# Will this change to a Trainium2 kernel pass its check?

The kernel runs 3 model parts in a row (amd135, samvit, qwen05) on the 8 cores of one Trainium2 chip. It is written with Tile and Bass and kept as a source tree under src/, which a build step joins into one file. The check builds it, runs it in the instruction-level simulator with the race detector on, and compares the outputs with a reference. The source before the change passes.

## The change

~~~diff
--- a/src/amd135/attention.py
+++ b/src/amd135/attention.py
@@ -8,7 +8,6 @@
 BY_ACT = (1, 2, 4, 7, 10)
 BLOCKS = (3, 2, 1, 0)
 UNITS = [(j, i) for j in BLOCKS for i in range(MINE)]
-FIRST, EACH = 5, 1
 TURNS = {"score": 2, "lower": 3, "rise": 2, "turn": 2, "leave": 2}
 class Causal(Chain):
     def __init__(self, env, l):
@@ -52,12 +51,7 @@
     def rise(self, u):
         n = self.keys(u)
         return softmax.exponentials(self.env, self.low[u % 3][:, :n], self.col(u, 0), self.probs[u % 2][:, :n], self.col(u, 1))
-    def bridge(self, u, n):
-        out = self.psP[u % 2][:].rearrange("p b k -> p (b k)").bitcast(F32)
-        for _ in range(n):
-            self.env.pe.matmul(out, self.env.consts.ident[:], self.v[:, :4, :P], start=True, stop=True)
     def turn(self, u):
-        self.bridge(u, EACH)
         for b in range(key_blocks(UNITS[u][0])):
             m = self.env.pe.transpose(self.psP[u % 2][:, b, :], self.probs[u % 2][:, b * P : (b + 1) * P], self.env.consts.ident[:])
         return m
@@ -80,7 +74,6 @@
         self.finished[j] = ("dve", self.flow.mark("dve", m))
     def order(self):
         self.score_pair(0)
-        self.bridge(0, FIRST)
         self.go("lower", 0), self.go("lower", 1)
         self.go("score", 2)
         self.go("lower", 2)
--- a/src/amd135/ffn.py
+++ b/src/amd135/ffn.py
@@ -9,11 +9,12 @@
     hT, st = [a[f"{pre}h{i}T"] for i in range(2)], [a[f"{pre}fst{i}"] for i in range(2)]
     hidT = [a[f"{pre}hid{i}T"] for i in range(2)]
     xm = a[pre + "xm"]
+    norm.rms_squares(env, xm, a[pre + "junk"], st[OWN])
     norm.rms_features(env, pre + "psT", xm, hT[OWN], lambda c: env.columns["am"].col("g_m", l * CHUNKS + c), (4, 5))
     ffn.share(talk, "hT", hT[OWN][:], hT[OTHER][:])
+    norm.rms_scale(env, st[OWN], EPS)
+    ffn.share(talk, "st", st[OWN][:, 0:2], st[OTHER][:, 0:2])
     env.residual.settle()
-    norm.rms_scale(env, xm[:], a[pre + "junk"][:], st[OWN], EPS)
-    ffn.share(talk, "st", st[OWN][:, 0:2], st[OTHER][:, 0:2])
     env.stream.hold(hT[OTHER][:, 0, :])
     env.stream.open(window)
     weights = lambda g: [env.stream.get(f"{pre}w_{n}{g}") for n in ("gate", "up")]
--- a/src/amd135/qkv.py
+++ b/src/amd135/qkv.py
@@ -3,6 +3,7 @@
 from src.common import norm
 from src.common.env import ACT, BF16, CORES, F32, P
 from src.common.matmul import project
+from src.common.order import copy_on
 from src.common.routes import PAIR, QUAD
 def run(env, l, talk, window, meanwhile):
     a, pre = env.arena, f"a{l}."
@@ -12,17 +13,18 @@
     env.stream.open(window, first)
     env.residual.settle()
     meanwhile()
-    scale = norm.rms_scale(env, xb[:], a[pre + "junk"][:], a[pre + "stats"], EPS)
-    _scaled(env, l, "q", _project(env, l, "q", hT, 0), scale)
-    _turned(env, l, "q")
-    _scaled(env, l, "k", _project(env, l, "k", hT, 2), scale)
-    _transposed(env, l, "q", 6, a[pre + "qTs"])
-    talk.send("q", lambda r: _query_moves(r, qT, a[pre + "qTs"]), QUAD)
-    _turned(env, l, "k")
-    _scaled(env, l, "v", _project(env, l, "v", hT, 4), scale)
+    norm.rms_squares(env, xb, a[pre + "junk"], a[pre + "stats"])
+    scale = norm.rms_scale(env, a[pre + "stats"], EPS)
+    ps = {n: _project(env, l, n, hT, bank) for n, bank in (("q", 0), ("k", 2), ("v", 4))}
+    for n in "qk":
+        _scaled(env, l, n, ps[n], scale)
+        _turned(env, l, n)
+    _scaled(env, l, "v", ps["v"], scale)
     vs, n = a[pre + "v.sb"], MINE * E
     talk.send("v", lambda r: [(to, v[:, r, :], vs[:, n * (to // 2) : n * (to // 2 + 1)]) for to in range(CORES)])
-    _transposed(env, l, "k", 7, a[pre + "kTs"])
+    _transposed(env, l, "q", (6, 0), a[pre + "qTs"])
+    talk.send("q", lambda r: _query_moves(r, qT, a[pre + "qTs"]), QUAD)
+    _transposed(env, l, "k", (7, 1), a[pre + "kTs"])
     talk.send("k", lambda r: [(to, kT[:, r], a[pre + "kTs"][:, to // 2]) for to in range(CORES)])
     talk.wait("q", 4 * QUAD, [qT[:]])
     talk.wait("k", CORES * PAIR, [kT[:]])
@@ -42,12 +44,13 @@
     a, pre = env.arena, f"a{l}.{n}"
     heads = lambda t: t[:].rearrange("p (h e) -> p h e", e=E)
     rope.turn(env, heads(a[pre + ".sb"]), a["a.cos"], a["a.sin"], heads(a[pre + ".t1"]), heads(a[pre + ".t2"]), heads(a[pre + ".rot"]))
-def _transposed(env, l, n, bank, sent):
+def _transposed(env, l, n, banks, sent):
     rot = env.arena[f"a{l}.{n}.rot"]
-    ps = env.arena.banks(f"a{l}.{n}.psT", bank, [P, 4, 2, P], BF16)
-    for h in range(HEADS):
-        w, i = divmod(h, MINE)
-        for part, slot in places(i):
-            env.pe.transpose(ps[part, w, slot, :], rot[:, h * E : (h + 1) * E], env.consts.ident[:])
-    env.dve.tensor_copy(out=sent[:], in_=ps[:])
+    for i, (bank, engine) in enumerate(zip(banks, ("act", "dve"))):
+        ps = env.arena.banks(f"a{l}.{n}.psT", bank, [P, 2, 2, P], BF16)
+        for h in range(HEADS // 2 * i, HEADS // 2 * (i + 1)):
+            w, k = divmod(h, MINE)
+            for part, slot in places(k):
+                env.pe.transpose(ps[part, w % 2, slot, :], rot[:, h * E : (h + 1) * E], env.consts.ident[:])
+        copy_on(env, engine, sent[:, 2 * i : 2 * i + 2], ps[:])
 
--- a/src/common/norm.py
+++ b/src/common/norm.py
@@ -1,10 +1,14 @@
 from src.common.env import ACT, ALU
+from src.common.matmul import column_groups
 from src.common.root import inverse_root
 from src.common.transpose import transpose_affine
 def rms_features(env, name, xb, hT, gain, banks):
     return transpose_affine(env, name, banks, xb, hT, gain, None, xb.shape[1] // 128)
-def rms_scale(env, xb, junk, stats, eps):
-    env.act.activation(junk, xb, ACT.Square, scale=xb.shape[1] ** -0.5, accum_out=stats[:, 0:1])
+def rms_squares(env, xb, junk, stats):
+    for i, (lo, hi) in enumerate(column_groups(xb.shape[1])):
+        env.act.activation(junk[:, lo:hi], xb[:, lo:hi], ACT.Square, scale=xb.shape[1] ** -0.5, accum_out=stats[:, 2 + i : 3 + i])
+def rms_scale(env, stats, eps):
+    env.dve.tensor_tensor(out=stats[:, 0:1], in0=stats[:, 2:3], in1=stats[:, 3:4], op=ALU.add)
     inverse_root(env, stats[:, 1:2], stats[:, 0:1], eps)
     return stats[:, 1:2]
 def ln_features(env, pre, x, gain, bias, eps, banks):
~~~

## Review

The change touches attention.py, ffn.py, qkv.py and norm.py. Which files make up src/, and how many lines does each have?

~~~text
$ wc -l src/*
    1 src/NAME
  115 src/amd135/attention.py
   17 src/amd135/config.py
   25 src/amd135/ffn.py
   11 src/amd135/loads.py
   13 src/amd135/merge.py
   50 src/amd135/plan.py
   52 src/amd135/qkv.py
   16 src/amd135/rope.py
   25 src/amd135/setup.py
  206 src/build.py
   36 src/common/activate.py
   56 src/common/arena.py
   28 src/common/chain.py
   28 src/common/columns.py
   25 src/common/consts.py
   21 src/common/env.py
   59 src/common/exchange.py
   17 src/common/ffn.py
   23 src/common/flow.py
    9 src/common/handover.py
   58 src/common/hidden.py
   18 src/common/matmul.py
   20 src/common/norm.py
   10 src/common/order.py
   17 src/common/residual.py
   21 src/common/root.py
   37 src/common/routes.py
   13 src/common/softmax.py
   70 src/common/stream.py
   25 src/common/transpose.py
   16 src/main.py
   76 src/qwen05/attention.py
   17 src/qwen05/config.py
   28 src/qwen05/ffn.py
   32 src/qwen05/inputs.py
   18 src/qwen05/loads.py
   15 src/qwen05/merge.py
   20 src/qwen05/output.py
   47 src/qwen05/plan.py
   31 src/qwen05/qkv.py
   59 src/qwen05/setup.py
   76 src/samvit/attention.py
   10 src/samvit/config.py
   23 src/samvit/ffn.py
   17 src/samvit/loads.py
   17 src/samvit/merge.py
   39 src/samvit/plan.py
   34 src/samvit/qkv.py
   38 src/samvit/setup.py
   99 src/schedule.py
   15 src/windows.py
 1849 total
~~~

The listing shows src/amd135/qkv.py with 52 lines. In which order does the old code issue projections, scaling, rotation, transposes and sends, and which banks do the projections take?

~~~text
$ cat -n src/amd135/qkv.py | sed -n '1,52p'
1	from src.amd135.config import CHUNKS, D, E, EPS, HEADS, MINE, SETS, places
2	from src.amd135 import rope
3	from src.common import norm
4	from src.common.env import ACT, BF16, CORES, F32, P
5	from src.common.matmul import project
6	from src.common.routes import PAIR, QUAD
7	def run(env, l, talk, window, meanwhile):
8	    a, pre = env.arena, f"a{l}."
9	    kT, v, qT = a[pre + "kT"], a[pre + "v"], a[pre + "qT"]
10	    xb, hT = a[pre + "xb"], a[pre + "hT"]
11	    first = norm.rms_features(env, pre + "psT", xb, hT, lambda c: env.columns["a"].col("g_a", l * CHUNKS + c), (6, 7))
12	    env.stream.open(window, first)
13	    env.residual.settle()
14	    meanwhile()
15	    scale = norm.rms_scale(env, xb[:], a[pre + "junk"][:], a[pre + "stats"], EPS)
16	    _scaled(env, l, "q", _project(env, l, "q", hT, 0), scale)
17	    _turned(env, l, "q")
18	    _scaled(env, l, "k", _project(env, l, "k", hT, 2), scale)
19	    _transposed(env, l, "q", 6, a[pre + "qTs"])
20	    talk.send("q", lambda r: _query_moves(r, qT, a[pre + "qTs"]), QUAD)
21	    _turned(env, l, "k")
22	    _scaled(env, l, "v", _project(env, l, "v", hT, 4), scale)
23	    vs, n = a[pre + "v.sb"], MINE * E
24	    talk.send("v", lambda r: [(to, v[:, r, :], vs[:, n * (to // 2) : n * (to // 2 + 1)]) for to in range(CORES)])
25	    _transposed(env, l, "k", 7, a[pre + "kTs"])
26	    talk.send("k", lambda r: [(to, kT[:, r], a[pre + "kTs"][:, to // 2]) for to in range(CORES)])
27	    talk.wait("q", 4 * QUAD, [qT[:]])
28	    talk.wait("k", CORES * PAIR, [kT[:]])
29	    talk.wait("v", CORES * PAIR, [v[:]])
30	def _query_moves(rank, qT, sent):
31	    parity = 0 if rank in SETS[0] else 1
32	    j = SETS[parity].index(rank)
33	    return [(2 * w + parity, qT[:, j], sent[:, w]) for w in range(4)]
34	def _project(env, l, n, hT, bank):
35	    ps = env.arena.banks(f"a{l}.ps_{n}", bank, [P, D], F32)
36	    project(env, ps, hT, [env.stream.get(f"a{l}.w_{n}")])
37	    env.stream.free(f"a{l}.w_{n}")
38	    return ps
39	def _scaled(env, l, n, ps, scale):
40	    env.act.activation(env.arena[f"a{l}.{n}.sb"][:], ps[:], ACT.Copy, scale=scale)
41	def _turned(env, l, n):
42	    a, pre = env.arena, f"a{l}.{n}"
43	    heads = lambda t: t[:].rearrange("p (h e) -> p h e", e=E)
44	    rope.turn(env, heads(a[pre + ".sb"]), a["a.cos"], a["a.sin"], heads(a[pre + ".t1"]), heads(a[pre + ".t2"]), heads(a[pre + ".rot"]))
45	def _transposed(env, l, n, bank, sent):
46	    rot = env.arena[f"a{l}.{n}.rot"]
47	    ps = env.arena.banks(f"a{l}.{n}.psT", bank, [P, 4, 2, P], BF16)
48	    for h in range(HEADS):
49	        w, i = divmod(h, MINE)
50	        for part, slot in places(i):
51	            env.pe.transpose(ps[part, w, slot, :], rot[:, h * E : (h + 1) * E], env.consts.ident[:])
52	    env.dve.tensor_copy(out=sent[:], in_=ps[:])
~~~

The old run sends q, then v, then k, while the change sends v, q, k. Hazards named: bank overlap in PSUM at 0, 1, 6, 7; send order against semaphore counts. How does exchange.py count and wait?

~~~text
$ cat -n src/common/exchange.py | sed -n '1,59p'
1	from contextlib import contextmanager
2	from concourse import bass
3	from src.common.env import CORES, P
4	from src.common.routes import PAIR, arms, engines
5	GROUP = [list(range(CORES))]
6	PORT = 4
7	TARGETS = 4
8	def transfers(rank, to, lanes, dst, src, end):
9	    if src.shape[0] != P:
10	        return [bass.RemoteDMATransfer(dma_engine_mask=sum(1 << e for e in lanes), srcs=[bass.Src(src)], dsts=[end(dst)])]
11	    out, rows = [], P // len(lanes)
12	    for i, e in enumerate(lanes):
13	        pieces = []
14	        for k in range(rows // PORT):
15	            first = rows * i + PORT * ((k + rank + to) % (rows // PORT))
16	            group = slice(first, first + PORT)
17	            pieces.append(([bass.Src(src[group])], [end(dst[group])]))
18	        out.append(bass.RemoteDMATransfer(dma_engine_mask=1 << e, pieces=pieces))
19	    return out
20	class Talk:
21	    def __init__(self, env, cc, names):
22	        self.env, self.cc = env, cc
23	        self.arrive = dict(zip(names, cc.sems))
24	        self.local, self.spread = cc.sems[len(names) :]
25	        self.sent = []
26	    def send(self, name, moves, width=PAIR, arrivals=None, acquire=(), last=False):
27	        self.sent.append((moves, width))
28	        for rank, places in arms(self.env):
29	            out = [self._transfers(name, rank, to, places[to], width, dst, src) for to, dst, src in moves(rank)]
30	            for k in range(0, len(out), TARGETS):
31	                self.cc.remote_dma_fused([t for ts in out[k : k + TARGETS] for t in ts], local_sem=self.local)
32	            if not out:
33	                self.cc.wait_entry_barrier(synchronizes=list(self.cc.shared_outs))
34	            if last:
35	                self._wait_for_reads(rank)
36	            if arrivals and arrivals(rank):
37	                self.wait(name, arrivals(rank) * width, acquire)
38	    def _wait_for_reads(self, rank):
39	        done = [(width, src) for moves, width in self.sent for _, _, src in moves(rank)]
40	        if done:
41	            self.cc.wait_inc(self.local, sum(w for w, _ in done), acquire_for_writing=[s for _, s in done], block_collective=True)
42	    def _transfers(self, name, rank, to, at, width, dst, src):
43	        end = lambda ap: bass.Dst(ap, rid=at.rid, pnc=at.pnc, write_sem=self.arrive[name].sem)
44	        return transfers(rank, to, engines(rank, to, width), dst, src, end)
45	    def gather(self, name, dst, src, pattern):
46	        cc = self.cc
47	        n = cc.remote_dma_broadcast_einops(dst, src, remote_sem=self.arrive[name], repeat=pattern, local_sem=self.spread)
48	        cc.wait_inc(self.spread, self.env.pool.remote_dma_broadcast_local_sem_inc, acquire_for_writing=[src], block_collective=True)
49	        self.wait(name, n, [dst])
50	    def wait(self, name, n, acquire):
51	        self.cc.wait_inc(self.arrive[name], n, acquire=acquire)
52	class Exchange:
53	    def __init__(self, env):
54	        self.env = env
55	    @contextmanager
56	    def open(self, outs, names):
57	        args = dict(replica_groups=GROUP, sems=len(names) + 2, shared_outs=[o[:] for o in outs], alternate_barrier_sems=True)
58	        with self.env.tc.collective(**args) as cc:
59	            yield Talk(self.env, cc, names)
~~~

How do the old lines of src/amd135/ffn.py share hT and st, and where does settle stand, which the change moves behind both shares?

~~~text
$ cat -n src/amd135/ffn.py | sed -n '1,25p'
1	from src.amd135.config import CHUNKS, EPS, GROUPS
2	from src.common import ffn, norm
3	from src.common.activate import Gated
4	from src.common.ffn import OTHER, OWN
5	from src.common.hidden import Hidden
6	ORDER = ((OWN, 0), (OTHER, 0), (OTHER, 1), (OWN, 1))
7	def run(env, l, talk, xb, window):
8	    a, pre = env.arena, f"a{l}."
9	    hT, st = [a[f"{pre}h{i}T"] for i in range(2)], [a[f"{pre}fst{i}"] for i in range(2)]
10	    hidT = [a[f"{pre}hid{i}T"] for i in range(2)]
11	    xm = a[pre + "xm"]
12	    norm.rms_features(env, pre + "psT", xm, hT[OWN], lambda c: env.columns["am"].col("g_m", l * CHUNKS + c), (4, 5))
13	    ffn.share(talk, "hT", hT[OWN][:], hT[OTHER][:])
14	    env.residual.settle()
15	    norm.rms_scale(env, xm[:], a[pre + "junk"][:], st[OWN], EPS)
16	    ffn.share(talk, "st", st[OWN][:, 0:2], st[OTHER][:, 0:2])
17	    env.stream.hold(hT[OTHER][:, 0, :])
18	    env.stream.open(window)
19	    weights = lambda g: [env.stream.get(f"{pre}w_{n}{g}") for n in ("gate", "up")]
20	    two = lambda n: [a[f"{pre}{n}{i}"] for i in range(2)]
21	    Hidden(env, pre[:-1], ORDER, weights, Gated(env, two("silu"), two("hid"), st), hT, hidT, ((2, 3), (0, 1)), (4, 5)).run()
22	    env.stream.free(*(f"{pre}w_{n}{g}" for g in range(GROUPS) for n in ("gate", "up")))
23	    down = [env.stream.get(f"{pre}w_down{g}") for g in range(GROUPS)]
24	    ffn.finish(env, talk, pre[:-1], xb, hidT, down, (6, 2), last=True)
25	    env.stream.free(*(f"{pre}w_down{g}" for g in range(GROUPS)))
~~~

exchange.py gives each name one arrive semaphore. Which tiles does settle in residual.py write, and must it precede the statistics?

~~~text
$ cat -n src/common/residual.py | sed -n '1,17p'
1	from src.common.env import ALU
2	class Residual:
3	    def __init__(self, env, x):
4	        self.env, self.x, self.due = env, x, None
5	    def add(self, term, cols=slice(None)):
6	        self.env.dve.tensor_tensor(out=self.x[:, cols], in0=term, in1=self.x[:, cols], op=ALU.add)
7	    def rounded(self, terms, xb, engine):
8	        x = self.x
9	        for cols, t in terms:
10	            self.env.dve.tensor_tensor(out=xb[:, cols], in0=t[:], in1=x[:, cols], op=ALU.add)
11	        self.due = lambda: [engine.tensor_tensor(out=x[:, cols], in0=t[:], in1=x[:, cols], op=ALU.add) for cols, t in terms]
12	    def restart(self, xb):
13	        self.due = lambda: self.env.pool.tensor_copy(out=self.x[:], in_=xb)
14	    def settle(self):
15	        if self.due:
16	            self.due()
17	        self.due = None
~~~

The change slices the columns with column_groups, imported from src/common/matmul.py. For a width of D, does it give exactly two groups, as the fixed stats columns 2 and 3 of the new rms_scale demand?

~~~text
$ cat -n src/common/matmul.py | sed -n '1,18p'
1	from src.common.env import F32, P
2	HALF = 512
3	def accumulate(env, out, pairs, last=False):
4	    pairs = list(pairs)
5	    return [env.pe.matmul(out, l, r, start=i == 0, stop=i == len(pairs) - 1) for i, (l, r) in enumerate(pairs)][-1 if last else 0]
6	def column_groups(width):
7	    return [(c, min(c + HALF, width)) for c in range(0, width, HALF)]
8	def project(env, ps, hT, weights):
9	    chunks = [(w, k) for w in weights for k in range(w.shape[1])]
10	    cols = column_groups(weights[0].shape[2])
11	    return [accumulate(env, ps[:, lo:hi], [(hT[:, c, :], w[:, k, lo:hi]) for c, (w, k) in enumerate(chunks)]) for lo, hi in cols][0]
12	def project_banks(env, name, bank, hT, weights):
13	    out = []
14	    for k, (lo, hi) in enumerate(column_groups(weights[0].shape[2])):
15	        ps = env.arena.banks(name, bank + k, [P, hi - lo], F32)
16	        project(env, ps, hT, [w[:, :, lo:hi] for w in weights])
17	        out.append((slice(lo, hi), ps))
18	    return out
~~~

The diff of norm.py shows rms_features delegating to transpose.py. What does transpose_affine return as first, which banks and engines does it use, and when does it read the block of xb?

~~~text
$ cat -n src/common/transpose.py | sed -n '1,25p'
1	from src.common.env import ACT, ALU, BF16, P
2	from src.common.order import copy_on
3	def blocks_to_psum(env, name, bank, src, blocks):
4	    ps = env.arena.banks(name, bank, [P, len(blocks), P], BF16)
5	    return ps, [env.pe.transpose(ps[:, i, :], src[:, c * P : (c + 1) * P], env.consts.ident[:]) for i, c in enumerate(blocks)][0]
6	def transpose_plain(env, name, bank, src, dst, n, engine):
7	    ps, _ = blocks_to_psum(env, name, bank, src, range(n))
8	    copy_on(env, engine, dst, ps[:])
9	def transpose_halves(env, name, banks, src, dst, n):
10	    firsts = []
11	    for bank, engine, blocks in zip(banks, ("act", "dve"), (range(n // 2), range(n // 2, n))):
12	        ps, first = blocks_to_psum(env, name, bank, src, blocks)
13	        copy_on(env, engine, dst[:, blocks.start : blocks.stop, :], ps[:])
14	        firsts.append(first)
15	    return firsts[0]
16	def transpose_affine(env, name, banks, src, dst, gain, bias, n):
17	    halves = (range(n // 2), range(n // 2, n))
18	    ps, firsts = zip(*(blocks_to_psum(env, name, bank, src, blocks) for bank, blocks in zip(banks, halves)))
19	    for i in range(n // 2):
20	        c = halves[0][i]
21	        env.act.activation(dst[:, c, :], ps[0][:, i, :], ACT.Identity, scale=gain(c), bias=bias(c) if bias else 0.0)
22	        c = halves[1][i]
23	        op1 = dict(scalar2=bias(c), op1=ALU.add) if bias else dict(scalar2=None)
24	        env.dve.tensor_scalar(out=dst[:, c, :], in0=ps[1][:, i, :], scalar1=gain(c), op0=ALU.mult, **op1)
25	    return firsts[0]
~~~

qkv.py gave PSUM shapes of D, 4, 2 and P to the banks. Which numbers are D, HEADS, MINE, E, CHUNKS and what does places return for each local head index in src/amd135/config.py?

~~~text
$ cat -n src/amd135/config.py | sed -n '1,17p'
1	KEY = "amd135"
2	LAYERS = 2
3	D, CHUNKS = 768, 6
4	HEADS, E = 12, 64
5	FH = 1024
6	GROUPS = FH // 512
7	EPS = 1e-6
8	SCALE = 0.125
9	MINE = 3
10	SETS = ((0, 3, 4, 7), (1, 2, 5, 6))
11	KEYS = 1024
12	HIDE = -1.0e30
13	LO, HI = slice(0, 64), slice(64, 128)
14	def places(i):
15	    return (((LO, 0),), ((HI, 0),), ((LO, 1), (HI, 1)))[i]
16	def key_blocks(j):
17	    return 2 * (j + 1)
~~~

The change removes bridge from turn and order of src/amd135/attention.py, whose matmul wrote psP with start and stop. Does any later line read psP beyond what transposes write, so that bridge had initialized it or held an order?

~~~text
$ cat -n src/amd135/attention.py | sed -n '1,60p'
1	from src.amd135.config import E, KEYS, MINE, SCALE, SETS, key_blocks, places
2	from src.common import softmax
3	from src.common.chain import Chain
4	from src.common.env import BF16, F32, P
5	from src.common.matmul import accumulate
6	from src.common.order import copy_on
7	from src.common.routes import QUAD
8	BY_ACT = (1, 2, 4, 7, 10)
9	BLOCKS = (3, 2, 1, 0)
10	UNITS = [(j, i) for j in BLOCKS for i in range(MINE)]
11	FIRST, EACH = 5, 1
12	TURNS = {"score": 2, "lower": 3, "rise": 2, "turn": 2, "leave": 2}
13	class Causal(Chain):
14	    def __init__(self, env, l):
15	        super().__init__(env, len(UNITS), TURNS)
16	        a, pre = env.arena, f"a{l}."
17	        self.kT, self.v, self.qT, self.st = (a[pre + n] for n in ("kT", "v", "qT", "ast"))
18	        some = lambda n, count: [a[f"{pre}{n}{i}"] for i in range(count)]
19	        self.low, self.probs, self.pT, self.out = some("low", 3), some("probs", 2), some("pT", 2), some("mix", 4)
20	        self.s = [a.banks(pre + "S", 2 * k, [P, KEYS], F32) for k in range(2)]
21	        self.psP = [a.banks(pre + "psP", 4 + k, [P, 8, P], BF16) for k in range(2)]
22	        self.o = [a.banks(pre + "O", 6 + k, [P, MINE, E], F32) for k in range(2)]
23	        self.mask, self.finished = a["a.mask"], {}
24	    def keys(self, u):
25	        return key_blocks(UNITS[u][0]) * P
26	    def col(self, u, k):
27	        j, i = UNITS[u]
28	        c = 16 * j + 4 * k + i
29	        return self.st[:, c : c + 1]
30	    def leaver(self, u):
31	        return "act" if u in BY_ACT else "dve"
32	    def _products(self, u):
33	        j, i = UNITS[u]
34	        out = []
35	        for b in range(0, key_blocks(j), 4):
36	            part, slot = places(i)[(b // 4) % len(places(i))]
37	            e = min(b + 4, key_blocks(j))
38	            args = (self.s[u % 2][:, b * P : e * P], self.qT[part, j, slot, :], self.kT[part, b:e, slot, :])
39	            out.append(lambda args=args: self.env.pe.matmul(*args, start=True, stop=True))
40	        return out
41	    def score(self, u):
42	        return [m() for m in self._products(u)][-1]
43	    def score_pair(self, u):
44	        self.flow.wait("pe", *(self.marks["lower"][w - 2] for w in (u, u + 1) if w >= 2))
45	        steps = [m for pair in zip(self._products(u), self._products(u + 1)) for m in pair]
46	        last = [m() for m in steps][-1]
47	        self.marks["score"][u] = self.marks["score"][u + 1] = ("pe", self.flow.mark("pe", last))
48	    def lower(self, u):
49	        n = self.keys(u)
50	        mask = self.mask[:, UNITS[u][0] % 2, KEYS - n :]
51	        return softmax.masked_low(self.env, self.s[u % 2][:, :n], mask, self.low[u % 3][:, :n], self.col(u, 0), SCALE)
52	    def rise(self, u):
53	        n = self.keys(u)
54	        return softmax.exponentials(self.env, self.low[u % 3][:, :n], self.col(u, 0), self.probs[u % 2][:, :n], self.col(u, 1))
55	    def bridge(self, u, n):
56	        out = self.psP[u % 2][:].rearrange("p b k -> p (b k)").bitcast(F32)
57	        for _ in range(n):
58	            self.env.pe.matmul(out, self.env.consts.ident[:], self.v[:, :4, :P], start=True, stop=True)
59	    def turn(self, u):
60	        self.bridge(u, EACH)
~~~

The second half of attention.py holds leave, the order of the units and the merge sends. What reads psP after the transposes, and what does the order say about the first unit once bridge is gone?

~~~text
$ cat -n src/amd135/attention.py | sed -n '61,115p'
61	        for b in range(key_blocks(UNITS[u][0])):
62	            m = self.env.pe.transpose(self.psP[u % 2][:, b, :], self.probs[u % 2][:, b * P : (b + 1) * P], self.env.consts.ident[:])
63	        return m
64	    def leave(self, u):
65	        n = key_blocks(UNITS[u][0])
66	        return copy_on(self.env, self.leaver(u), self.pT[u % 2][:, :n, :], self.psP[u % 2][:, :n, :])
67	    def mix(self, u):
68	        j, i = UNITS[u]
69	        pairs = [(self.pT[u % 2][:, b, :], self.v[:, b, i * E : (i + 1) * E]) for b in range(key_blocks(j))]
70	        return accumulate(self.env, self.o[j % 2][:, i, :], pairs, last=True)
71	    def go_mix(self, u):
72	        j, i = UNITS[u]
73	        self.go("mix", u, *([self.finished[j + 2]] if i == 0 and j + 2 in self.finished else []))
74	    def finish(self, j):
75	        st, last = self.st[:, 16 * j : 16 * j + 16], UNITS.index((j, MINE - 1))
76	        self.flow.wait("dve", self.marks["mix"][last], self.marks["rise"][last])
77	        self.flow.follow("dve", self.env.dve.reciprocal(out=st[:, 8:11], in_=st[:, 4:7]))
78	        inv = st[:, 8:11].unsqueeze(2).broadcast_to([P, MINE, E])
79	        m = softmax.scale_heads(self.env, self.out[j][:], self.o[j % 2][:], inv)
80	        self.finished[j] = ("dve", self.flow.mark("dve", m))
81	    def order(self):
82	        self.score_pair(0)
83	        self.bridge(0, FIRST)
84	        self.go("lower", 0), self.go("lower", 1)
85	        self.go("score", 2)
86	        self.go("lower", 2)
87	        self.go("rise", 0), self.go("rise", 1)
88	        for u in range(len(UNITS)):
89	            self.go("turn", u)
90	            self.go("leave", u)
91	            if u % 3 == 0 and u + 3 < len(UNITS):
92	                self.score_pair(u + 3)
93	            if u % 3 == 2:
94	                self.go("score", u + 3)
95	            self.go("lower", u + 3)
96	            self.go("rise", u + 2)
97	            if u:
98	                self.go_mix(u - 1)
99	                if u % 3 == 0:
100	                    self.finish(UNITS[u - 1][0])
101	        self.go_mix(len(UNITS) - 1)
102	        self.finish(0)
103	    def tiles(self):
104	        moving = [*self.low, *self.probs, *self.pT, *self.psP, *self.s, *self.o, self.st]
105	        read = {"pe": [self.qT, self.kT, self.v, self.env.consts.ident], "act": [], "dve": [self.mask]}
106	        ends = [((e, self.flow.count[e]), [*moving, *read[e]]) for e in read]
107	        return [*((self.finished[j], [self.out[j]]) for j in BLOCKS), *ends]
108	def run(env, l, talk):
109	    a, n = env.arena, MINE * E
110	    t, mixed = Causal(env, l), a[f"a{l}.mixed"]
111	    t.section("causal", t.order, t.tiles)
112	    for j in BLOCKS:
113	        flat = t.out[j][:].rearrange("p h e -> p (h e)")
114	        talk.send("mix", lambda r: [(SETS[r % 2][j], mixed[:, n * (r // 2) : n * (r // 2 + 1)], flat)], QUAD)
115	    talk.wait("mix", 4 * QUAD, [mixed[:]])
~~~

attention.py lines 61-66 show that leave reads the blocks that turn transposes, so no read needs bridge data. config.py gives D 768, so two column groups 0-512 and 512-768. Open hazards: order held by bridge, PSUM banks, multi-engine sends, settle. How does chain.py order PE against the section's tiles?

~~~text
$ cat -n src/common/chain.py | sed -n '1,28p'
1	class Chain:
2	    ENGINE = {"score": "pe", "lower": "dve", "rise": "act", "turn": "pe", "mix": "pe"}
3	    READS = {"lower": "score", "rise": "lower", "turn": "rise", "leave": "turn", "mix": "leave"}
4	    FREED = {"score": "lower", "lower": "rise", "rise": "turn", "turn": "leave", "leave": "mix"}
5	    def __init__(self, env, units, turns):
6	        self.env, self.flow, self.units, self.turns = env, env.flow, units, turns
7	        self.marks = {s: {} for s in (*self.ENGINE, "leave")}
8	    def engine(self, stage, u):
9	        return self.ENGINE.get(stage) or self.leaver(u)
10	    def leaver(self, u):
11	        raise NotImplementedError
12	    def go(self, stage, u, *more):
13	        if not 0 <= u < self.units:
14	            return
15	        e, need = self.engine(stage, u), list(more)
16	        if stage in self.READS:
17	            need.append(self.marks[self.READS[stage]][u])
18	        if stage in self.FREED and u >= self.turns[stage]:
19	            need.append(self.marks[self.FREED[stage]][u - self.turns[stage]])
20	        self.flow.wait(e, *need)
21	        self.marks[stage][u] = (e, self.flow.mark(e, getattr(self, stage)(u)))
22	    def section(self, name, order, tiles):
23	        done = {}
24	        with self.env.tc.tile_critical(name=name, done=done):
25	            self.flow.begin()
26	            order()
27	            for (engine, count), some in tiles():
28	                done.setdefault((self.flow.sems[engine], count), []).extend(t[:] for t in some)
~~~

residual.py showed that settle, after rounded, issues the engine's additions into x from the terms of rounded. In src/amd135/merge.py, which engine and which terms does it get before ffn, and which banks do these terms hold when rms_features asks for banks 4 and 5?

~~~text
$ cat -n src/amd135/merge.py | sed -n '1,13p'
1	from src.amd135.config import CHUNKS
2	from src.common.matmul import project_banks
3	from src.common.transpose import transpose_halves
4	def run(env, l, window):
5	    a, pre = env.arena, f"a{l}."
6	    mixT = a[pre + "mixT"]
7	    if not l:
8	        env.columns["am"].turn(3)
9	    first = transpose_halves(env, pre + "psM", (4, 5), a[pre + "mixed"], mixT, CHUNKS)
10	    env.stream.open(window, first)
11	    out = project_banks(env, pre + "ps_o", 0, mixT, [env.stream.get(pre + "w_o")])
12	    env.stream.free(pre + "w_o")
13	    env.residual.rounded(out, a[pre + "xm"], env.dve)
~~~

merge.py lines 11-13 give settle the PSUM terms of banks 0 and 1 on DVE; no bank request lies between its old and new place in ffn.py. The effect of the new send order stays open.

## Verdict

1. The change removes PE's bridge matmuls, sends v before q and k, splits each q/k transpose over two banks and two copying engines, splits the square sums into two column groups and moves them ahead of settle in ffn.
2. Bridge: attention.py 59-66 transposes every block that leave reads. The waits and marks of Chain.go count other instructions, so no count or order is lost.
3. Banks 0 and 1: ps_q lies there; its last reader, _scaled on ACT, is issued before the new transposes, and v stays in banks 4-5.
4. Coverage: heads 0-5 give w 0-1, heads 6-11 w 2-3; places fills both slots and both halves.
5. Statistics: width 768 gives groups 0-512 and 512-768, hence columns 2 and 3. The share uses columns 0-1.
6. Settle: ps_o in banks 0-1 is read on DVE still before Hidden asks for those banks; x is not read by the squares or shares.
7. Sends: each name has its own arrival semaphore with unchanged totals, and the waits follow all three sends.
8. The heaviest risk is the new send order and the two-writer sources in the arms of send. It is open; ffn's hT already has two writers. It likely holds.

Forecast: passes.

## The check

~~~text
tile_stack_amd135_samvit_qwen05.py: 50 modules, 1695 lines
Relative error of output 0 in the simulator: 6.336e-03
Relative error of output 1 in the simulator: 7.975e-03
Relative error of output 2 in the simulator: 8.595e-03
1 passed
~~~

## What the pass rests on

The changed kernel passed, output errors 6.336e-03 to 8.595e-03. The change defers settle in ffn.py, whose DVE terms lie in PSUM banks 0 and 1 by merge.py 11-13, so its place ahead of Hidden may matter most. When does src/common/hidden.py request its banks, and which engines fill them?

~~~text
$ cat -n src/common/hidden.py | sed -n '1,58p'
1	from src.common.env import BF16, F32, P
2	from src.common.matmul import HALF, accumulate
3	from src.common.order import alternate
4	BLOCKS = HALF // P
5	class Hidden:
6	    def __init__(self, env, pre, order, weights, activate, hT, hidT, banks, folds):
7	        self.env, self.flow, self.order, self.weights, self.activate = env, env.flow, order, weights, activate
8	        self.hT, self.hidT = hT, hidT
9	        a, n = env.arena, len(weights(0))
10	        self.ps = [[a.banks(f"{pre}.psU", b, [P, HALF], F32) for b in pair] for pair in banks]
11	        self.psH = [a.banks(f"{pre}.psH", b, [P, BLOCKS, P], BF16) for b in folds]
12	        assert all(len(p) == n for p in self.ps)
13	        self.products, self.ready, self.folded, self.left = [], [], [], []
14	    def run(self):
15	        env, tiles = self.env, {}
16	        ws = [w for _, g in self.order for w in self.weights(g)]
17	        flat = [t for pair in self.ps for t in pair]
18	        with env.tc.tile_critical(name="hidden", done=tiles):
19	            self.flow.begin()
20	            for k in range(len(self.order)):
21	                self._step(k)
22	            self._fold(len(self.order) - 1)
23	            inner = self.activate.tiles
24	            shared = [*self.hidT, *self.psH]
25	            tiles.update(self.flow.done({"pe": [*self.hT, *ws, *flat, *shared, *inner, env.consts.ident], "act": [*flat, *shared, *inner], "dve": [*flat, *shared, *inner]}))
26	    def _step(self, k):
27	        who, g = self.order[k]
28	        marks = []
29	        for i, w in enumerate(self.weights(g)):
30	            ps = self.ps[k % 2][i]
31	            if k >= 2:
32	                self.flow.wait("pe", self.activate.read[k - 2][i])
33	            last = accumulate(self.env, ps[:], [(self.hT[who][:, c, :], w[:, c, :]) for c in range(w.shape[1])], last=True)
34	            marks.append(("pe", self.flow.mark("pe", last)))
35	            if i == 0 and k:
36	                self._fold(k - 1)
37	        self.products.append(marks)
38	        hid_free = self.folded[k - 2] if k >= 2 else None
39	        self.ready.append(self.activate.step(self.flow, k, who, g, self.ps[k % 2], marks, hid_free))
40	        if k:
41	            self._leave(k - 1)
42	    def _fold(self, k):
43	        if k >= 2:
44	            self.flow.wait("pe", self.left[k - 2])
45	        self.flow.wait("pe", self.ready[k])
46	        hid, ps = self.activate.hid[k % 2], self.psH[k % 2]
47	        for b in range(BLOCKS):
48	            last = self.env.pe.transpose(ps[:, b, :], hid[:, b * P : (b + 1) * P], self.env.consts.ident[:])
49	        self.folded.append(("pe", self.flow.mark("pe", last)))
50	        if k == len(self.order) - 1:
51	            self._leave(k)
52	    def _leave(self, k):
53	        who, g = self.order[k]
54	        engine = alternate(k, "act", "dve")
55	        self.flow.wait(engine, self.folded[k])
56	        out = self.hidT[who][:, g * BLOCKS : (g + 1) * BLOCKS, :]
57	        copy = self.env.act.copy if engine == "act" else self.env.dve.tensor_copy
58	        self.left.append((engine, self.flow.mark(engine, copy(out, self.psH[k % 2][:]))))
~~~

A later settle would read PSUM tiles that newer tiles overlap. What do the documents say of a tile placed at a fixed offset over a tile that is still to be used: release, wait, or refusal?

~~~text
$ grep -rnE 'offset=|tile slot|waiting for tile|released? .*(last use|overlap)|overlap.*offset' docs/trainium-docs/programming-models/02-tile.md
(library or docs, not printed)
~~~

hidden.py line 10 requests psU and lines 30-34 let PE fill the second pair, banks 0 and 1, at step 1. The grep in 02-tile.md points to line 48, on tiles placed with offset=: Tile holds back a tile's first write until no use remains of the tiles that were written on the same bytes before it. What do lines 44-66 say of such tiles?

~~~text
$ cat -n docs/trainium-docs/programming-models/02-tile.md | sed -n '44,68p'
(library or docs, not printed)
~~~

A late settle would make the old tile's last read follow the critical section on DVE. Does the library's stub of Tile name an error or a deadlock for a tile used after a newer overlapping tile was written?

~~~text
$ grep -rnE 'overlapping tile|last use|deadlocked?|already released|used after|tile slot' lib/concourse/tile_rust.pyi
(nothing)
~~~

Line 48 of 02-tile.md, on tiles placed with offset=, has Tile hold back a tile's first write until no use remains of the tiles that were written on the same bytes before it; the search of the stub printed nothing. Does the build refuse the kernel once settle follows Hidden's run?

The change defers settle past both shares; its place ahead of Hidden is likely what keeps that safe. merge.py 11-13 leaves DVE reads of ps_o in PSUM banks 0 and 1 pending until settle. Hidden's step 1 makes PE write psU tiles in banks 0 and 1, and DVE waits in that section for PE's products. With settle behind Hidden, PE should wait for ps_o's last use on DVE, while DVE's manual order puts that use behind work that needs PE: a cycle that Tile's scheduler should refuse at the build.

~~~diff
--- a/src/amd135/ffn.py
+++ b/src/amd135/ffn.py
@@ -14,12 +14,12 @@
     ffn.share(talk, "hT", hT[OWN][:], hT[OTHER][:])
     norm.rms_scale(env, st[OWN], EPS)
     ffn.share(talk, "st", st[OWN][:, 0:2], st[OTHER][:, 0:2])
-    env.residual.settle()
     env.stream.hold(hT[OTHER][:, 0, :])
     env.stream.open(window)
     weights = lambda g: [env.stream.get(f"{pre}w_{n}{g}") for n in ("gate", "up")]
     two = lambda n: [a[f"{pre}{n}{i}"] for i in range(2)]
     Hidden(env, pre[:-1], ORDER, weights, Gated(env, two("silu"), two("hid"), st), hT, hidT, ((2, 3), (0, 1)), (4, 5)).run()
+    env.residual.settle()
     env.stream.free(*(f"{pre}w_{n}{g}" for g in range(GROUPS) for n in ("gate", "up")))
     down = [env.stream.get(f"{pre}w_down{g}") for g in range(GROUPS)]
     ffn.finish(env, talk, pre[:-1], xb, hidT, down, (6, 2), last=True)
~~~

The likely result is a deadlock at the build: Tile's scheduler should report that a psU tile of the hidden section waits for a slot held by a ps_o tile, whose last DVE read follows that section; the simulator should never start.

~~~text
tile_stack_amd135_samvit_qwen05.py: 50 modules, 1695 lines
E   concourse.bass_interp.DeadlockException: Deadlock detected!
E   Tile a0_psU_26_2177 (needed by I-7581, InstRemoteWaitInc from src/common/hidden.py:18) is waiting for a slot of tag 'offset=0 bytes=2048 bufs=1 align_bytes=32' of pool 'banks' (bufs=1); all of that tag's slots are held by a0_ps_o_20_1834.
E   If the tiles on a line above must be live at the same time, raise bufs= for their tag or give some of them another tag.
E   If tiles on the same bytes must be live at the same time, give one of them other bytes, for example with offset= or a larger ring window.
Core 0 deadlocked waiting for tile slot a0_psU_26_2177 (space=PSUM, bytes=262144, tag=Some("offset=0 bytes=2048 bufs=1 align_bytes=32_banks_98")) in I-7581
(cores stuck: [0]; every core's waits and its program are in check.log)
1 failed
~~~

## Why

In src/amd135/ffn.py the change moves settle behind the share of st but leaves it ahead of Hidden. By merge.py, settle has DVE add the ps_o tiles of PSUM banks 0 and 1 into x; hidden.py takes psU tiles in the same two banks. With this order the check passed. One further run moved only settle, to a place behind Hidden's run: Tile's scheduler stopped the build, as a0_psU_26_2177, needed by I-7581 from hidden.py:18, waited for a slot held by a0_ps_o_20_1834. The runs do not isolate the removed bridge, the split transposes, the split squares or the send order v, q, k.

In these runs the kernel passed with settle's reads of ps_o issued ahead of Hidden's section, and the build deadlocked with them issued behind it.

Read before the verdict: src/amd135/qkv.py:1-52, src/common/exchange.py:1-59, src/amd135/ffn.py:1-25, src/common/residual.py:1-17, src/common/matmul.py:1-18, src/common/transpose.py:1-25, src/amd135/config.py:1-17, src/amd135/attention.py:1-60, src/amd135/attention.py:61-115, src/common/chain.py:1-28, src/amd135/merge.py:1-13.
